# Will this change to a Trainium2 kernel pass its check?

The kernel runs 3 model parts in a row (llama1b, internvit, internlm) on the 8 cores of one Trainium2 chip. It is written with Tile and Bass and kept as a source tree under src/, which a build step joins into one file. The check builds it, runs it in the instruction-level simulator with the race detector on, and compares the outputs with a reference. The source before the change passes.

## The change

~~~diff
--- a/src/common/arena.py
+++ b/src/common/arena.py
@@ -43,8 +43,11 @@
         self.arena, self.ring, self.slot, self.tile = arena, ring, slot, tile
     def __getitem__(self, key):
         return self.tile[key]
-    def give(self):
-        self.arena.weave.give(self.ring, self.slot)
+    def give(self, after=None):
+        if after is None:
+            self.arena.weave.give(self.ring, self.slot)
+        else:
+            self.ring.put(after.landed.time, self.slot)
 class Arena:
     def __init__(self, weave, pool, psum, buffers, fixed):
         self.weave, self.pool, self.psum = weave, pool, psum
--- a/src/common/norm.py
+++ b/src/common/norm.py
@@ -3,6 +3,7 @@
 from src.common.exchange import Exchange
 from src.common.kit import ACT, BF16, CORES, F32, OP, P
 def power(kit, out, x, scale=1.0, bias=0.0):
+    kit.nc.scalar.preload_act_table_set("natural_log_exp_and_others")
     kit.nc.scalar.activation(out, x, ACT.Ln, scale=scale, bias=bias)
     kit.nc.scalar.activation(out, out, ACT.Exp, scale=-0.5)
 def buffers(prefix, width, first, last, blocks, mean, copies=1):
@@ -40,7 +41,7 @@
             s.give()
         yield POOL, 0.1
         self.exchange.send(sums[:], repeat="R p k t -> S (R p) k t")
-        sums.give()
+        sums.give(self.exchange)
         yield self.exchange.landed
         self.rstd = yield from kit.take(self.prefix + "rstd", [P, n], F32)
         total = []
--- a/src/common/output.py
+++ b/src/common/output.py
@@ -2,30 +2,28 @@
 from src.common.exchange import Exchange
 from src.common.kit import BF16, P
 from src.common.matmul import transposes
-def buffers(prefix, m, first, last, copies=2):
-    return {prefix + "nat": (256 * m, first, last, copies)}
+def buffers(prefix, blocks, first, last, copies=4):
+    return {prefix + "nat": (256 * blocks, first, last, copies)}
 class Rows:
-    def __init__(self, kit, prefix, out, m, blocks):
-        self.kit, self.prefix, self.out, self.m = kit, prefix, out, m
-        self.rows = kit.nc.dram_tensor(prefix + "rows", [P * blocks, 1024 * m], BF16)
-        spans = [self.rows[b * P : b * P + P, :].rearrange("p (m r c) -> p m r c", m=m, r=8) for b in range(blocks)]
-        self.exchanges = [Exchange(span) for span in spans]
-    def block(self, y, b):
-        kit, m = self.kit, self.m
-        bank = yield from kit.bank((P, m, P), BF16)
-        nat = yield from kit.take(self.prefix + "nat", [P, m, P])
-        yield PE, mm(P * m)
-        transposes(kit, bank, [y[:, i, b * P : b * P + P] for i in range(m)])
-        yield from kit.copy(nat[:], bank[:], m * P, 2)
+    def __init__(self, kit, prefix, out, parts):
+        self.kit, self.prefix, self.out, self.parts = kit, prefix, out, parts
+        self.rows = kit.nc.dram_tensor(prefix + "rows", list(out.shape), BF16, addr_space="Shared")
+        self.exchanges = {key: Exchange(self.span(self.rows, key).rearrange("(b p) (r c) -> p b r c", p=P, r=8)) for key in parts}
+    def span(self, of, key):
+        at, blocks, half = self.parts[key]
+        return of[at : at + blocks * P, 1024 * half : 1024 * half + 1024]
+    def stage(self, y, key, ready, rank):
+        kit, x, n = self.kit, self.exchanges[key], self.parts[key][1]
+        yield ready
+        bank = yield from kit.bank((P, n, P), BF16)
+        nat = yield from kit.take(self.prefix + "nat", [P, n, P])
+        yield PE, mm(P * n)
+        transposes(kit, bank, [y[:, b * P : b * P + P] for b in range(n)])
+        yield from kit.copy(nat[:], bank[:], n * P, 2)
         bank.give()
         yield POOL, 0.1
-        self.exchanges[b].send(nat[:], repeat="R p m c -> S p m R c")
-        nat.give()
-    def stage(self, y, ready, order):
-        for b in order:
-            yield ready(b)
-            yield from self.block(y, b)
-        for x in self.exchanges:
-            yield x.landed
-        self.kit.nc.sync.dma_start(out=self.out[:, :], in_=self.rows[:, :])
+        x.send(nat[:], repeat="R p b c -> S p b R c")
+        nat.give(x)
+        yield x.landed
+        kit.nc.sync.dma_start(out=self.span(self.out, key), in_=self.span(self.rows, key))
 
--- a/src/internlm/mlp.py
+++ b/src/internlm/mlp.py
@@ -1,4 +1,3 @@
-import concourse.bass as bass
 from src.common import costs
 from src.common.costs import DVE, PE, POOL, mm
 from src.common.exchange import Exchange
@@ -60,10 +59,8 @@
     bank.give()
 def down(kit, halves, hidT, x, place, ex):
     nc = kit.nc
-    rank = nc.tensor.partition_id()
     part = kit.tile("m_part", [T, cfg.D])
-    here = [place[:, bass.ds((7 - rank) * P + n, 512)] for n in (0, 512)]
-    yield from kit.weave.all(RANK, [("lm down", columns(kit, halves[n // 1024], hidT, x, here[n // 512 % 2], part, n)) for n in range(0, cfg.D, 512)])
+    yield from kit.weave.all(RANK, [("lm down", columns(kit, halves[n // 1024], hidT, x, place[:, n % 1024 : n % 1024 + 512], part, n)) for n in range(0, cfg.D, 512)])
     yield POOL, 0.1
     ex["parts"].send(part[:].rearrange("t (s c) -> t s c", s=8), rearrange="R t S c -> S t R c")
     yield ex["parts"].landed
--- a/src/internlm/plan.py
+++ b/src/internlm/plan.py
@@ -8,7 +8,7 @@
     **{f"m_{n}{q}": (QUARTER, W if q == 3 else V, LM, 1) for n in ("gate", "up") for q in range(4)},
     "m_down0": (2 * FB * 1024, LM, LM, 1),
     "m_down1": (2 * FB * 1024, LM, LM, 1),
-    "m_place": (2 * 15 * 128, LM, LM, 1),
+    "m_place": (2 * 8 * 128, LM, LM, 1),
     "m_h_own": (2 * 2 * T, LM, LM, 1),
     "m_h_all": (2 * KB * T, LM, LM, 1),
     "m_silu": (4 * 512, LM, LM, 1),
--- a/src/internlm/run.py
+++ b/src/internlm/run.py
@@ -6,11 +6,12 @@
         yield event
     yield s.last_loads
     halves = [weights.load_down(kit, half) for half in range(2)]
-    place = weights.placement(kit)
+    place = yield from weights.placement(kit)
     ex = mlp.exchanges(kit)
     yield POOL, 2.5
     kit.lm_epochs.open(*ex.values())
     yield s.y1_ready[0]
+    kit.weave.set(s.lm_hidden, 8.0)
     x = s.y1[:, : mlp.T]
     yield from mlp.normed(kit, x, ex)
     out = {}
--- a/src/internlm/weights.py
+++ b/src/internlm/weights.py
@@ -1,3 +1,4 @@
+import concourse.bass as bass
 from src.common.kit import P
 from src.common.stream import Quarters, blocks, rows
 from src.internlm import config as cfg
@@ -13,8 +14,11 @@
     src = rows(kit.ins["internlm_w_down"][:, :])[:, :, 1024 * half : 1024 * half + 1024]
     return Loaded(out, kit.stream.load(out, blocks(out, src)))
 def placement(kit):
-    t = kit.tile("m_place", [P, 15, P])
-    kit.nc.gpsimd.memset(t[:], 0.0)
-    kit.nc.vector.tensor_copy(t[:, 7, :], kit.consts.ident[:])
-    return t[:].rearrange("p a b -> p (a b)")
+    nc = kit.nc
+    out = kit.tile("m_place", [P, 8, P])
+    yield "DVE", 1.5
+    rank = nc.vector.partition_id()
+    nc.vector.memset(out[:], 0.0)
+    nc.vector.tensor_copy(out[:, bass.ds(rank, 1), :], kit.consts.ident[:].unsqueeze(1))
+    return out[:].rearrange("p a b -> p (a b)")
 
--- a/src/internvit/enter.py
+++ b/src/internvit/enter.py
@@ -23,5 +23,5 @@
     c.give()
     yield POOL, 0.1
     h_out.send(h[:], repeat="R p t -> S p R t")
-    h.give()
+    h.give(h_out)
 
--- a/src/internvit/plan.py
+++ b/src/internvit/plan.py
@@ -30,6 +30,6 @@
     **attention.buffers("v_", HEADS, TB, V2, V2, 4),
     **normed("v0_", M, V),
     **normed("v1_", V2, LM),
-    **output.buffers("v_out_", 1, V2, LM),
+    **output.buffers("v_out_", 2, LM, LM),
 }
 
--- a/src/internvit/run.py
+++ b/src/internvit/run.py
@@ -56,6 +56,7 @@
     kit.arena.split([4, 6])
     lm_weights.load_quarters(s.lm_gate_up, [3])
     weave.set(s.last_loads)
-    y1 = y[:].rearrange("p (m t) -> p m t", m=1)
-    yield from s.rows[1].stage(y1, lambda b: done[(b + 1) // 2], range(config.TB))
+    yield s.lm_hidden
+    for i, cols in enumerate(config.SPANS):
+        weave.add(f"output 1 {i}", s.rows[1].stage(y[:, cols], i, done[i], (7,)), (7,))
 
--- a/src/llama1b/attn.py
+++ b/src/llama1b/attn.py
@@ -10,5 +10,5 @@
     yield gather.opened
     yield POOL, 0.1
     gather.send(mix[:], repeat="R p m t -> S p R m t")
-    mix.give()
+    mix.give(gather)
 
--- a/src/llama1b/out_proj.py
+++ b/src/llama1b/out_proj.py
@@ -27,5 +27,5 @@
     stats.give()
     yield POOL, 0.1
     h_all.send(h[:], repeat="R p m t -> S p R m t")
-    h.give()
+    h.give(h_all)
 
--- a/src/llama1b/plan.py
+++ b/src/llama1b/plan.py
@@ -51,6 +51,6 @@
     "l_y": (2 * 2 * T, M, LM, 1),
     **attention.buffers("l_", HEADS, TB, A, B),
     **norm.buffers("l_", N, A, B, 2, False),
-    **output.buffers("l_out_", 2, V2, LM),
+    **output.buffers("l_out_", 2, M, LM),
 }
 
--- a/src/llama1b/run.py
+++ b/src/llama1b/run.py
@@ -14,7 +14,7 @@
         self.y_ready = [[Event() for _ in G] for _ in range(2)]
         self.q_folded, self.kv_folded, self.tables_made, self.vectors_made, self.own_made = (Event() for _ in range(5))
         self.opened_m, self.gate_up_free, self.down_free, self.y1_made, self.last_loads = (Event() for _ in range(5))
-        self.mixed = [Event() for _ in G]
+        self.mixed, self.lm_hidden = [Event() for _ in G], Event()
         self.hid = [{} for _ in G]
 def start(kit):
     nc, s, weave = kit.nc, State(), kit.weave
@@ -81,7 +81,7 @@
     yield from mlp.down(kit, s.down[half], s.hid[g]["hid"], part)
     yield POOL, 0.1
     recv.send(part[:], rearrange="R p S t -> S p R t")
-    part.give()
+    part.give(recv)
     kit.weave.add(f"finish {half} {g}", mlp.finish(kit, s, g, half, recv), rank)
 def second_halves(kit, s):
     for g in G:
@@ -93,7 +93,7 @@
     stat = [received(kit, "l_stat", config.N) for _ in range(3)]
     hs = [Exchange(kit.tile(f"l_h_all{g}", [P, 8, 2, config.N])[:]) for g in range(2)]
     yield POOL, 2.5
-    kit.epochs.open(*mix, *stat[:2], *hs, *s.rows[0].exchanges, *s.rows[1].exchanges)
+    kit.epochs.open(*mix, *stat[:2], *hs, *s.rows[0].exchanges.values(), *s.rows[1].exchanges.values())
     mix.append(Exchange(None))
     hs.append(Exchange(None))
     for g in G:
@@ -115,8 +115,10 @@
     s.recv0 = [Exchange(kit.tile(f"l_recv0{g}", [P, 8, config.N])[:]) for g in G]
     s.recv1 = [Exchange(kit.tile("l_recv1", [P, 8, config.N])[:]) for _ in G]
     weave.set(s.vectors_made)
-    for half in s.y_ready:
-        for event in half:
-            yield event
-    yield from s.rows[0].stage(s.y[:], lambda b: s.y_ready[1][b // 2], range(config.TB))
+    for half in range(2):
+        for g in G:
+            if half or g == 2:
+                yield s.lm_hidden
+            part = s.rows[0].stage(s.y[:, half, config.tokens(g)], (g, half), s.y_ready[half][g], (7,))
+            weave.add(f"output 0 {g} {half}", part, (7,))
 
--- a/src/schedule.py
+++ b/src/schedule.py
@@ -6,6 +6,7 @@
 from src.common.weave import Weave
 from src.internlm import plan as lm_plan
 from src.internlm import run as lm_run
+from src.internvit import config as vit
 from src.internvit import plan as vit_plan
 from src.internvit import run as vit_run
 from src.llama1b import plan
@@ -23,7 +24,10 @@
     kit.epochs, kit.lm_epochs = (Epochs(kit, name, semaphores) for name in ("main", "lm"))
     kit.stream = Stream(kit, 4)
     s = llama_run.start(kit)
-    s.rows = [Rows(kit, "l_out_", kit.outs[0], 2, 6), Rows(kit, "v_out_", kit.outs[1], 1, 5)]
+    s.rows = [
+        Rows(kit, "l_out_", kit.outs[0], {(g, half): (256 * g, 2, half) for g in range(3) for half in range(2)}),
+        Rows(kit, "v_out_", kit.outs[1], {i: (c.start, (c.stop - c.start) // 128, 0) for i, c in enumerate(vit.SPANS)}),
+    ]
     kit.weave.add("loads", llama_run.loads(kit, s), (0,))
     kit.weave.add("llama", llama_run.controller(kit, s), (0,))
     kit.weave.add("vit", vit_run.controller(kit, s), (0,))
~~~

## Review

The change alters when arena slots are given back, adds an activation-table preload, splits the output rows and moves the placement. What do the arena's give and take in src/common/arena.py do with a slot and its ring?

~~~text
$ cat -n src/common/arena.py | sed -n '1,80p'
1	import random
2	from src.common.kit import BF16, F32
3	from src.common.weave import Ring
4	SBUF = 212800
5	BANK = 2048
6	def merge(*tables):
7	    out = {}
8	    for t in tables:
9	        assert not out.keys() & t.keys(), out.keys() & t.keys()
10	        out |= t
11	    return out
12	def pack(buffers, fixed, order):
13	    placed, out = [], {}
14	    def put(name, at):
15	        size, first, last, _ = buffers[name]
16	        placed.append((at, at + size, first, last))
17	        out.setdefault(name, []).append(at)
18	    for name, at in fixed.items():
19	        for one in at if isinstance(at, list) else [at]:
20	            put(name, one)
21	    for name in order:
22	        size, first, last, _ = buffers[name]
23	        busy = sorted((a, b) for a, b, f, l in placed if f <= last and first <= l)
24	        at = 0
25	        for a, b in busy:
26	            if at + size <= a:
27	                break
28	            at = max(at, b)
29	        put(name, at)
30	    return out, max(b for _, b, _, _ in placed)
31	def place(buffers, fixed):
32	    names = [n for n, b in buffers.items() if n not in fixed for _ in range(b[3])]
33	    weight = {n: b[0] * (b[2] - b[1] + 1) for n, b in buffers.items()}
34	    for seed in range(400):
35	        shake = random.Random(seed).random
36	        order = sorted(names, key=lambda n: -weight[n] * (1 + (shake() if seed else 0.0)))
37	        out, top = pack(buffers, fixed, order)
38	        if top <= SBUF:
39	            return out
40	    raise AssertionError(f"the plan does not fit; the last order needs {top} bytes")
41	class Held:
42	    def __init__(self, arena, ring, slot, tile):
43	        self.arena, self.ring, self.slot, self.tile = arena, ring, slot, tile
44	    def __getitem__(self, key):
45	        return self.tile[key]
46	    def give(self):
47	        self.arena.weave.give(self.ring, self.slot)
48	class Arena:
49	    def __init__(self, weave, pool, psum, buffers, fixed):
50	        self.weave, self.pool, self.psum = weave, pool, psum
51	        self.sizes = {n: ((b[0] + 31) // 32 * 32, *b[1:]) for n, b in buffers.items()}
52	        self.at = place(self.sizes, fixed)
53	        self.rings = {n: Ring(at) for n, at in self.at.items()}
54	        self.banks, self.count = {"any": Ring(range(8)), "pair": Ring(())}, 0
55	    def make(self, name, offset, shape, dtype):
56	        size = 4 if dtype == F32 else 2
57	        for s in shape[1:]:
58	            size *= s
59	        assert size <= self.sizes[name][0], (name, size)
60	        self.count += 1
61	        return self.pool.tile(shape, dtype, name=f"{name}_{self.count}", offset=offset)
62	    def tile(self, name, shape, dtype):
63	        return self.make(name, self.rings[name].take(), shape, dtype)
64	    def again(self, name, copy, shape, dtype=BF16):
65	        return self.make(name, self.at[name][copy], shape, dtype)
66	    def take(self, name, shape, dtype):
67	        ring = self.rings[name]
68	        slot = yield ring
69	        return Held(self, ring, slot, self.make(name, slot, shape, dtype))
70	    def pair_up(self, pairs):
71	        for a, b in pairs:
72	            self.banks["any"].move((a, b), self.banks["pair"], [a])
73	    def split(self, firsts):
74	        for a in firsts:
75	            self.banks["pair"].move((a,), self.banks["any"], [a, a + 1])
76	    def bank(self, ring, shape, dtype):
77	        slot = yield self.banks[ring]
78	        self.count += 1
79	        tile = self.psum.tile(shape, dtype, name=f"{ring}_{self.count}", offset=slot * BANK)
80	        return Held(self, self.banks[ring], slot, tile)
~~~

The arena lines show that take waits on a Ring, and that give hands the slot to weave.give at line 47; tiles are made with explicit offsets at line 61. How do Ring, give, set and add in src/common/weave.py handle times, and does Ring have a put with a time first?

~~~text
$ cat -n src/common/weave.py | sed -n '1,80p'
1	from src.common.costs import AFTER
2	class Event:
3	    def __init__(self):
4	        self.time = None
5	class Ring:
6	    def __init__(self, slots, start=0.0):
7	        self.free = [(start, s) for s in slots]
8	        self.moves = {}
9	    def take(self):
10	        self.free.sort(key=lambda x: x[0])
11	        return self.free.pop(0)[1]
12	    def put(self, time, slot):
13	        if slot in self.moves:
14	            self.moves.pop(slot).got(time, slot)
15	        else:
16	            self.free.append((time, slot))
17	    def move(self, slots, to, new):
18	        move = Move(set(slots), to, new)
19	        for s in slots:
20	            self.moves[s] = move
21	        free, self.free = self.free, []
22	        for time, slot in free:
23	            self.put(time, slot)
24	class Move:
25	    def __init__(self, missing, to, new):
26	        self.missing, self.to, self.new, self.time = missing, to, new, 0.0
27	    def got(self, time, slot):
28	        self.missing.discard(slot)
29	        self.time = max(self.time, time)
30	        if not self.missing:
31	            for s in self.new:
32	                self.to.put(self.time, s)
33	class Stream:
34	    def __init__(self, name, stage, rank, at):
35	        self.name, self.stage, self.rank, self.at = name, stage, rank, at
36	        self.wants, self.engine = None, None
37	    def time(self, engines):
38	        w = self.wants
39	        if w is None:
40	            return self.at
41	        if isinstance(w, Event):
42	            return None if w.time is None else max(self.at, w.time)
43	        if isinstance(w, Ring):
44	            return max(self.at, min(t for t, _ in w.free)) if w.free else None
45	        return max(self.at, engines[w[0]])
46	class Weave:
47	    def __init__(self):
48	        self.now, self.streams, self.log = 0.0, [], []
49	        self.engines = {e: 0.0 for e in AFTER}
50	        self.busy = dict.fromkeys(AFTER, 0.0)
51	    def add(self, name, stage, rank):
52	        self.streams.append(Stream(name, stage, rank, self.now))
53	    def set(self, event, after=0.0):
54	        event.time = self.now + after
55	    def give(self, ring, slot):
56	        ring.put(self.now, slot)
57	    def step(self, s, time):
58	        self.now, w, sent = time, s.wants, None
59	        if isinstance(w, Ring):
60	            sent = w.take()
61	        elif isinstance(w, tuple):
62	            engine, cost = w
63	            self.engines[engine] = self.now = time + cost
64	            self.busy[engine] += cost
65	            s.at = self.now + AFTER[engine]
66	        if not isinstance(w, tuple):
67	            s.at = time
68	        try:
69	            s.wants = s.stage.send(sent)
70	        except StopIteration:
71	            self.streams.remove(s)
72	            self.log.append((self.now, s.name))
73	    def sooner(self, costs, shy=()):
74	        shy = dict(shy)
75	        return min(costs.items(), key=lambda c: max(self.now, self.engines[c[0]]) + c[1] + shy.get(c[0], 0.0))
76	    def all(self, rank, stages):
77	        ends = []
78	        for name, stage in stages:
79	            ends.append(Event())
80	            self.add(name, self.then(stage, ends[-1]), rank)
~~~

weave.py shows that times order the issue of work: put at line 12 stores a time and take at line 9 picks the earliest. A put with a None time would break the sort at line 10. Does Exchange.send set landed.time at once, and what do Exchange and Epochs in src/common/exchange.py build out of semaphores?

~~~text
$ cat -n src/common/exchange.py | sed -n '1,80p'
1	from src.common.costs import exchange
2	from src.common.kit import ALL, F32
3	from src.common.weave import Event
4	class Exchange:
5	    def __init__(self, out):
6	        self.out, self.landed, self.opened = out, Event(), Event()
7	        self.kit = self.cc = self.sem = None
8	    def send(self, in_, **pattern):
9	        inc = self.cc.remote_dma_broadcast_einops(self.out, in_, remote_sem=self.sem, **pattern)
10	        self.cc.wait_inc(self.sem, inc, acquire=[self.out])
11	        size = 4 if in_.dtype == F32 else 2
12	        for s in in_.shape:
13	            size *= s
14	        self.kit.weave.set(self.landed, exchange(size if "repeat" in pattern else size / 8))
15	class Semaphores:
16	    def __init__(self, count):
17	        self.count, self.free = count, None
18	    def take(self, cc, n):
19	        if self.free is None:
20	            self.free = list(cc.sems)
21	        out, self.free = self.free[:n], self.free[n:]
22	        assert len(out) == n, "more exchanges than semaphores"
23	        return out
24	class Epochs:
25	    def __init__(self, kit, stream, semaphores):
26	        self.kit, self.stream, self.semaphores = kit, stream, semaphores
27	    def open(self, *exchanges):
28	        outs = [x.out for x in exchanges]
29	        new = self.semaphores.count if self.semaphores.free is None else 0
30	        with self.kit.tc.collective(replica_groups=ALL, shared_outs=outs, sems=new, stream=self.stream) as cc:
31	            cc.wait_entry_barrier(synchronizes=outs)
32	        for x, sem in zip(exchanges, self.semaphores.take(cc, len(exchanges))):
33	            x.kit, x.cc, x.sem = self.kit, cc, sem
34	            self.kit.weave.set(x.opened)
~~~

Exchange.send sets landed in the same step, so its time is set before a later give(after). One semaphore per exchange comes from a counted list. What does src/schedule.py pass as the semaphore count, and where are plans and fixed offsets merged?

~~~text
$ cat -n src/schedule.py | sed -n '1,60p'
1	from src.common import consts, vectors
2	from src.common.arena import Arena, merge
3	from src.common.exchange import Epochs, Semaphores
4	from src.common.output import Rows
5	from src.common.stream import Stream
6	from src.common.weave import Weave
7	from src.internlm import plan as lm_plan
8	from src.internlm import run as lm_run
9	from src.internvit import plan as vit_plan
10	from src.internvit import run as vit_run
11	from src.llama1b import plan
12	from src.llama1b import run as llama_run
13	def run(kit):
14	    buffers = merge(consts.BUFFERS, vectors.BUFFERS, plan.BUFFERS, vit_plan.BUFFERS, lm_plan.BUFFERS)
15	    fixed = {**plan.FIXED, **lm_plan.FIXED}
16	    with kit.tc.tile_pool(name="arena", bufs=1) as pool, kit.tc.psum_pool(name="banks", bufs=1) as psum:
17	        kit.weave = Weave()
18	        kit.arena = Arena(kit.weave, pool, psum, buffers, fixed)
19	        with kit.tc.manual_schedule():
20	            stages(kit)
21	def stages(kit):
22	    semaphores = Semaphores(52)
23	    kit.epochs, kit.lm_epochs = (Epochs(kit, name, semaphores) for name in ("main", "lm"))
24	    kit.stream = Stream(kit, 4)
25	    s = llama_run.start(kit)
26	    s.rows = [Rows(kit, "l_out_", kit.outs[0], 2, 6), Rows(kit, "v_out_", kit.outs[1], 1, 5)]
27	    kit.weave.add("loads", llama_run.loads(kit, s), (0,))
28	    kit.weave.add("llama", llama_run.controller(kit, s), (0,))
29	    kit.weave.add("vit", vit_run.controller(kit, s), (0,))
30	    kit.weave.add("lm", lm_run.controller(kit, s), (0,))
31	    kit.weave.run()
~~~

schedule.py gives 52 semaphores and two epoch streams, main and lm, under a manual schedule. The old Rows make 6 and 5 exchanges. In src/llama1b/run.py, where is the epoch opened, and what precedes the output rows?

~~~text
$ cat -n src/llama1b/run.py | sed -n '60,125p'
60	    for g in G:
61	        yield s.projected[g]
62	    kit.vec.add_own("lm_g_m", ins["internlm_g_m"])
63	    vit.add_vectors(kit.vec, ins)
64	    s.down = [weights.load_down(kit, half) for half in range(2)]
65	def own(kit, s, nat):
66	    yield s.turned[1]
67	    yield from enter.turn_own(kit, nat, s.x_own)
68	    yield from kit.vec.finish()
69	def mlps(kit, s, hs):
70	    for g in G:
71	        if g == 1:
72	            yield s.out_done[2]
73	        yield from mlp.hidden(kit, g, s.gu, hs[g], s.hid[g])
74	        kit.weave.set(s.hidden_done[g])
75	        if g == 0:
76	            yield s.opened_m
77	        yield from half_down(kit, s, g, 0, s.recv0[g], (1, 3, g))
78	    kit.weave.set(s.gate_up_free)
79	def half_down(kit, s, g, half, recv, rank):
80	    part = yield from kit.take("l_part", [P, 8, config.N])
81	    yield from mlp.down(kit, s.down[half], s.hid[g]["hid"], part)
82	    yield POOL, 0.1
83	    recv.send(part[:], rearrange="R p S t -> S p R t")
84	    part.give()
85	    kit.weave.add(f"finish {half} {g}", mlp.finish(kit, s, g, half, recv), rank)
86	def second_halves(kit, s):
87	    for g in G:
88	        yield from half_down(kit, s, g, 1, s.recv1[g], (8, g))
89	    kit.weave.set(s.down_free)
90	def controller(kit, s):
91	    weave = kit.weave
92	    mix = [Exchange(kit.tile("l_mix_all", [P, 8, 2, config.N])[:]) for _ in range(2)]
93	    stat = [received(kit, "l_stat", config.N) for _ in range(3)]
94	    hs = [Exchange(kit.tile(f"l_h_all{g}", [P, 8, 2, config.N])[:]) for g in range(2)]
95	    yield POOL, 2.5
96	    kit.epochs.open(*mix, *stat[:2], *hs, *s.rows[0].exchanges, *s.rows[1].exchanges)
97	    mix.append(Exchange(None))
98	    hs.append(Exchange(None))
99	    for g in G:
100	        weave.add(f"attn {g}", attn.stage(kit, s, g, mix[g]), (2, g))
101	        weave.add(f"out {g}", weave.then(out_proj.stage(kit, s, g, mix[g], stat[g], hs[g]), s.out_done[g]), (1, g))
102	    weave.add("mlps", mlps(kit, s, hs), (5,))
103	    yield s.projected[2]
104	    kit.arena.pair_up([(4, 5), (6, 7)])
105	    yield s.out_done[0]
106	    yield s.out_done[1]
107	    mix[2].out = kit.arena.again("l_mix_all", 0, [P, 8, 2, config.N])[:]
108	    hs[2].out = kit.tile("l_h_all2", [P, 8, 2, config.N])[:]
109	    yield POOL, 2.5
110	    kit.epochs.open(mix[2], stat[2], hs[2])
111	    yield s.out_done[2]
112	    kit.arena.split([4, 6])
113	    yield from kit.vec.finish()
114	    s.y = kit.tile("l_y", [P, 2, config.T])
115	    s.recv0 = [Exchange(kit.tile(f"l_recv0{g}", [P, 8, config.N])[:]) for g in G]
116	    s.recv1 = [Exchange(kit.tile("l_recv1", [P, 8, config.N])[:]) for _ in G]
117	    weave.set(s.vectors_made)
118	    for half in s.y_ready:
119	        for event in half:
120	            yield event
121	    yield from s.rows[0].stage(s.y[:], lambda b: s.y_ready[1][b // 2], range(config.TB))
~~~

Lines 96 and 110 open the epochs on the main stream; output rows were sent at line 121 after the wait on every y_ready event. New hazards: output slots live in phase M, and half-0 sends interleave with other POOL work. In src/llama1b/plan.py, who lies in M, V2 and LM?

~~~text
$ cat -n src/llama1b/plan.py | sed -n '1,60p'
1	from src.common import attention, norm, output
2	from src.common.sections import A, B, LM, M, M2, START, V, V2
3	from src.llama1b.config import FB, HEADS, KB, N, T, TB
4	QUARTER = 2 * KB * 1024 // 4
5	FIXED = {f"l_{n}{q}": at + q * QUARTER for n, at in (("gate", 0), ("up", 32768)) for q in range(4)}
6	FIXED |= {"l_down0": 65536, "l_down1": 81920, "l_x": [32768 + QUARTER + 4096 * i for i in range(6)]}
7	BUFFERS = {
8	    **{f"l_gate{q}": (QUARTER, START, M2, 1) for q in range(4)},
9	    **{f"l_up{q}": (QUARTER, A if q else START, M2, 1) for q in range(4)},
10	    "l_down0": (2 * FB * 1024, B, V, 1),
11	    "l_down1": (2 * FB * 1024, B, V2, 1),
12	    "l_wq": (2 * KB * 256, START, A, 1),
13	    "l_wk": (2 * KB * 64, START, START, 1),
14	    "l_wv": (2 * KB * 64, START, START, 1),
15	    "l_wkv": (2 * KB * 128, START, A, 1),
16	    "l_wo": (2 * KB * 256, START, B, 1),
17	    "l_g_a": (2 * KB, START, START, 1),
18	    "l_gain": (4 * KB, START, A, 1),
19	    "l_x": (4096, START, START, 6),
20	    "l_row": (8, START, A, 6),
21	    "l_diag": (4 * 128, START, A, 2),
22	    "l_turned": (4 * N, START, A, 2),
23	    "l_hT": (2 * KB * N, START, A, 2),
24	    "l_square": (2 * KB * 128, START, A, 1),
25	    "l_nat": (2 * TB * 256, START, START, 1),
26	    "l_tab": (2 * T, START, A, 2),
27	    "l_tab_nat": (2 * TB * 128, START, START, 2),
28	    "l_x_own": (2 * 2 * T, START, B, 1),
29	    "l_raw": (2 * N, START, A, 3),
30	    "l_turn": (4 * N, START, A, 4),
31	    "l_q": (2 * HEADS * T, START, B, 1),
32	    "l_k": (2 * T, START, B, 1),
33	    "l_v": (2 * T, START, B, 1),
34	    "l_mix": (2 * 2 * N, A, B, 2),
35	    "l_mix_all": (2 * KB * N, START, B, 2),
36	    "l_x_mid": (4 * 2 * T, START, V2, 1),
37	    "l_h_own": (2 * 2 * N, A, B, 2),
38	    "l_stat": (4 * N, START, B, 3),
39	    "l_h_all0": (2 * KB * N, START, M, 1),
40	    "l_h_all1": (2 * KB * N, START, M, 1),
41	    "l_h_all2": (2 * KB * N, B, M2, 1),
42	    "l_hid0": (2 * FB * N, A, V2, 1),
43	    "l_hid1": (2 * FB * N, M, V2, 1),
44	    "l_hid2": (2 * FB * N, M, V2, 1),
45	    "l_silu": (4 * N, A, M2, 2),
46	    "l_part": (2 * 8 * N, M, V2, 2),
47	    "l_recv00": (2 * 8 * N, M, M2, 1),
48	    "l_recv01": (2 * 8 * N, M, M2, 1),
49	    "l_recv02": (2 * 8 * N, M, V, 1),
50	    "l_recv1": (2 * 8 * N, M, V2, 3),
51	    "l_y": (2 * 2 * T, M, LM, 1),
52	    **attention.buffers("l_", HEADS, TB, A, B),
53	    **norm.buffers("l_", N, A, B, 2, False),
54	    **output.buffers("l_out_", 2, V2, LM),
55	}
~~~

The plan shows l_part, l_hid, l_recv1 and l_x_mid lasting to V2, and l_out_ would now begin in M, after tiles that end in B. Hazards: m_place written by DVE in LM over older tiles, and v_out_ beginning in LM. When does src/internvit/run.py set last_loads, against V2 work?

~~~text
$ cat -n src/internvit/run.py | sed -n '1,65p'
1	from src.common.costs import POOL
2	from src.common.exchange import Exchange
3	from src.common.kit import F32, P
4	from src.common.weave import Event
5	from src.internlm import weights as lm_weights
6	from src.internvit import attn, config, enter, mlp, out_proj, qkv, weights
7	from src.llama1b import run as llama_run
8	SPANS = range(len(config.SPANS))
9	def after(events, stage):
10	    for event in events:
11	        yield event
12	    yield from stage
13	def controller(kit, s):
14	    weave = kit.weave
15	    yield s.vectors_made
16	    x = s.y[:, 0, 128:]
17	    stats, hs = enter.exchanges(kit, "v0_")
18	    yield POOL, 2.5
19	    kit.epochs.open(*s.recv0, *s.recv1, *stats, *hs)
20	    weave.set(s.opened_m)
21	    for i in SPANS:
22	        weave.add(f"v enter {i}", after([s.y_ready[0][i]], enter.stage(kit, "v0_", ("g_a", "b_a"), x, i, stats[i], hs[i])), (1, i))
23	    yield s.hidden_done[1]
24	    w = weights.load(kit, "qkvo")
25	    yield s.gate_up_free
26	    s.lm_gate_up = lm_weights.gate_up(kit)
27	    lm_weights.load_quarters(s.lm_gate_up, range(3))
28	    qkv_t = qkv.prepare(kit)
29	    projected = [Event() for _ in SPANS]
30	    for i in SPANS:
31	        weave.add(f"v qkv {i}", weave.then(qkv.stage(kit, i, hs[i], w, qkv_t), projected[i]), (2, i))
32	    weave.add("l second halves", llama_run.second_halves(kit, s), (8,))
33	    yield projected[2]
34	    kit.arena.pair_up([(4, 5), (6, 7)])
35	    w |= weights.load(kit, ("up", "down"))
36	    mix = kit.tile("v_mix", [P, 1, config.T])
37	    mixes = [Exchange(kit.tile(f"v_mix_all{i}", [P, config.KB, config.width(i)])[:]) for i in SPANS]
38	    stats, hs = enter.exchanges(kit, "v1_")
39	    recv = [Exchange(kit.tile(f"v_recv{i}", [P, 8, config.width(i)])[:]) for i in SPANS]
40	    attended = [Event() for _ in SPANS]
41	    for i in SPANS:
42	        weave.add(f"v attn {i}", weave.then(attn.stage(kit, i, qkv_t, projected, mix, mixes[i]), attended[i]), (2, i))
43	    yield POOL, 2.5
44	    kit.epochs.open(*mixes, *stats, *hs, *recv)
45	    x_mid, y = kit.tile("v_x_mid", [P, config.T], F32), kit.tile("v_y", [P, config.T])
46	    done = [Event() for _ in SPANS]
47	    s.y1, s.y1_ready = y, done
48	    over = attended + s.y_ready[1]
49	    for i in SPANS:
50	        weave.add(f"v out {i}", out_proj.stage(kit, i, w, mixes[i], x, x_mid, stats[i], hs[i], s.mixed[i]), (1, i))
51	        one = mlp.stage(kit, i, (3, i), w, hs[i], x_mid, y, recv[i], done[i])
52	        weave.add(f"v mlp {i}", after(over, one) if i else one, (3, i))
53	    weave.set(s.y1_made)
54	    for event in over + [s.down_free]:
55	        yield event
56	    kit.arena.split([4, 6])
57	    lm_weights.load_quarters(s.lm_gate_up, [3])
58	    weave.set(s.last_loads)
59	    y1 = y[:].rearrange("p (m t) -> p m t", m=1)
60	    yield from s.rows[1].stage(y1, lambda b: done[(b + 1) // 2], range(config.TB))
~~~

vit/run.py line 60 shows done indexed by (b + 1) // 2, and lines 54 to 58 put last_loads after down_free and all of y_ready[1]. New hazard: two cores of a pair may both write and read one rows buffer. Which lines of lib/concourse say how race detection or remote writes treat one Shared buffer that both cores of a pair write?

~~~text
$ grep -rnE '(pair-shared|pair-Shared|Shared HBM|shared_hbm|Shared DRAM|SharedRdMirror).*(race|write|rd|detector|remote|RDMA|mirror|order|core)|(race|writes?|remote|RDMA|mirror).*(pair-shared|pair-Shared|Shared HBM|Shared DRAM)' lib/concourse
(library or docs, not printed)
~~~

The grep pointed to bass_interp.py lines 1283, 1701 to 1782 and 1847 for one buffer per pair with accesses mirrored to the sibling's detector. Lines 1701 and 1782 hold the mirror record and its replay. Do the messages there carry a received remote write to both cores of a pair?

~~~text
$ cat -n lib/concourse/bass_interp.py | sed -n '1698,1777p'
(library or docs, not printed)
~~~

Lines 1701 to 1722 show a pair_write_number on a mirrored landing where the receiving core has its own landing as well, so a Shared write that reaches both siblings is likely a known case. Which lines say whether each sibling's own semaphore then proves both landings, or whether a race is reported?

~~~text
$ grep -rnE '[pP]air[_ -]write' lib/concourse
(library or docs, not printed)
~~~

The hits pointed to race_detector.pyi lines 218 to 264, with on_sibling_pair_write_landing at line 261. What do those lines say proves a pair write landed for a core that waited only on its own semaphore?

~~~text
$ cat -n lib/concourse/race_detector.pyi | sed -n '208,285p'
(library or docs, not printed)
~~~

The stub gives on_sibling_pair_write_landing an arrival proof per landing, so a Shared landing is likely provable by either sibling; the body was not shown. The heaviest open point is the Shared landing. What does the replay docstring at bass_interp.py line 1782 say of a numbered pair write?

~~~text
$ cat -n lib/concourse/bass_interp.py | sed -n '1778,1812p'
(library or docs, not printed)
~~~

The replay docstring names, for a numbered record, a sibling landing whose write also lands on the replaying core, so the simulator has a case for it; those lines did not show what proof it demands, and that point stays open. The other hazards weigh less on the lines read, though ACT preload and engine order were not opened. Does the changed kernel pass the check?

## Verdict

1. Slots: give(after) stores landed.time instead of now. Exchange.send sets it (exchange.py line 14) before each changed give, and Ring.put (weave.py line 12) accepts it, so a slot returns later than before.
2. Memory: l_out_ nat now spans M to LM. It is taken once l_y exists, as l_y itself starts in M. v_out_ nat starts in LM, after lm_hidden, hence after last_loads, which follows down_free and y_ready[1] (vit/run.py lines 48 to 58). place (arena.py line 31) repacks by phase and refuses an overflow; whether it fits is likely but not computed.
3. Semaphores: one per exchange from 52. The rows need 6 plus one per span, where 6 plus 5 were opened before.
4. Order: lm_hidden is set after y1_ready[0], which needs neither output stage, so Weave has no circle there. The queues behind the earlier sends were not opened.
5. Placement: the identity now sits at block rank instead of a window shifted by 7 - rank, which selects the same columns. Tile likely orders PE behind the DVE writes.
6. The Ln and Exp table preload was not opened; it likely changes no value.
7. Heaviest: Shared rows are one buffer per pair, and both siblings land there. wait_inc takes the exchange's own semaphore (exchange.py line 10). bass_interp.py lines 1720 and 1782 have a numbered pair write, which is likely the case here and likely accepts either landing of equal data. Open, but weighed as safe.

Forecast: passes.

## The check

~~~text
tile_stack_llama1b_internvit_internlm.py: 39 modules, 1581 lines
Relative error of output 0 in the simulator: 4.234e-03
Relative error of output 1 in the simulator: 5.154e-03
Relative error of output 2 in the simulator: 6.706e-03
1 passed
~~~

## What the pass rests on

The check passed, so the open Shared landing did not fire, though the pass does not show why. The parts now start one by one, and stage in output.py has a ready argument. Which lines of src set y_ready and done, and which write the tiles s.y and y before them?

~~~text
$ grep -rnE 'y_ready|s\.y\b|s\.y\[|set\(done|done\)|yield ready|, y, |y\[:' src
src/internvit/mlp.py:19:def stage(kit, span, rank, w, h, x_mid, y, recv, done):
src/internvit/mlp.py:36:    nc.vector.tensor_add(y[:, cols], t[:], x_mid[:, cols])
src/internvit/mlp.py:39:    kit.weave.set(done)
src/internvit/run.py:16:    x = s.y[:, 0, 128:]
src/internvit/run.py:22:        weave.add(f"v enter {i}", after([s.y_ready[0][i]], enter.stage(kit, "v0_", ("g_a", "b_a"), x, i, stats[i], hs[i])), (1, i))
src/internvit/run.py:48:    over = attended + s.y_ready[1]
src/internvit/run.py:51:        one = mlp.stage(kit, i, (3, i), w, hs[i], x_mid, y, recv[i], done[i])
src/internvit/run.py:61:        weave.add(f"output 1 {i}", s.rows[1].stage(y[:, cols], i, done[i], (7,)), (7,))
src/common/output.py:15:    def stage(self, y, key, ready, rank):
src/common/output.py:17:        yield ready
src/common/output.py:21:        transposes(kit, bank, [y[:, b * P : b * P + P] for b in range(n)])
src/build.py:185:            if x not in begun and (x in m.strong or not any(needs(x, y, set()) for y in begun - set(order))):
src/llama1b/mlp.py:53:    kit.nc.vector.tensor_add(s.y[:, half, cols], bank[:, :N], s.x_mid[:, half, cols])
src/llama1b/mlp.py:55:    kit.weave.set(s.y_ready[half][g])
src/llama1b/run.py:14:        self.y_ready = [[Event() for _ in G] for _ in range(2)]
src/llama1b/run.py:114:    s.y = kit.tile("l_y", [P, 2, config.T])
src/llama1b/run.py:122:            part = s.rows[0].stage(s.y[:, half, config.tokens(g)], (g, half), s.y_ready[half][g], (7,))
~~~

The grep shows yield ready at output.py line 17 ahead of the transposes at line 21, y_ready set at llama1b/mlp.py line 55 after the add at 53, and done at internvit/mlp.py line 39 after 36. In lib/concourse, which lines say where a read before any write of a tile is reported?

~~~text
$ grep -rnE '(before|without) (any|being|a|it is) ?(write|written)|never written|unwritten|uninitialized' lib/concourse/tile_rust.pyi
(nothing)
~~~

The grep of tile_rust.pyi printed nothing, so where such a read is reported was not shown. In bass_interp.py, which lines raise for uninitialized bytes or for bytes that conflict with another tensor, at the run rather than at the build?

~~~text
$ grep -rnE '[Uu]ninitialized|potentially conflicting|unwritten' lib/concourse/bass_interp.py
(nothing)
~~~

bass_interp.py printed no line on uninitialized reads, so whether the build or the run reports one stays open. The wait picked is yield ready at output.py line 17, with the add at llama1b/mlp.py line 53 and the transposes at output.py line 21 as its two sides. Does the kernel fail by reading l_y before it is written?

The yield ready at output.py line 17 holds each part's transposes back until the event that mlp.finish or the vit mlp stage sets after its tensor_add into y. Without this wait the first llama part is issued right after l_y is made, ahead of the add at llama1b/mlp.py line 53. Its transposes on PE then read bytes of SBUF that l_y has not written, and the later add likely only waits behind that read.

~~~diff
--- a/src/common/output.py
+++ b/src/common/output.py
@@ -14,7 +14,6 @@
         return of[at : at + blocks * P, 1024 * half : 1024 * half + 1024]
     def stage(self, y, key, ready, rank):
         kit, x, n = self.kit, self.exchanges[key], self.parts[key][1]
-        yield ready
         bank = yield from kit.bank((P, n, P), BF16)
         nat = yield from kit.take(self.prefix + "nat", [P, n, P])
         yield PE, mm(P * n)
~~~

The check should fail with a bad read: a PE transpose reads bytes of l_y that are uninitialized or potentially conflicting with an older tile at that offset, likely in the simulator run and not as a RaceCondition.

~~~text
tile_stack_llama1b_internvit_internlm.py: 39 modules, 1580 lines
E   concourse.bass_interp.WorkerFailure: Worker process crashed during simulation: 1 (exit code 1), 2 (exit code 1), 3 (exit code 1), 4 (exit code 1), 5 (exit code 1), 6 (exit code 1), 7 (exit code 1), 8 (exit code 1)
E   Worker 1 raised RuntimeError: This instruction reads v_y_459_3143, but l_recv01_301_1688, which shares some of its bytes, wrote some of them last. On the chip the read gets l_recv01_301_1688's data there. This simulation keeps the two tensors in separate arrays, so it would get what v_y_459_3143's own array holds. (A tensor has an array of its own if a remote DMA names it and the run has two or more worker processes, if it is not an internal tile, and always under BASS_SIM_TILE_ARENA=0.) To read v_y_459_3143's data, move the write of l_recv01_301_1688 after this read. To read l_recv01_301_1688's data, read it through l_recv01_301_1688. If the kernel does not use those bytes, read only the part that v_y_459_3143 wrote, or write them through v_y_459_3143 first.
E   caused by RuntimeError: in instruction I-7134: OpDebugInfo(OpDebugInfoData { op_name: None, tensorizer_id: None, filename: Some("tile_stack_llama1b_internvit_internlm.py"), lineno: Some(277), bass_funcname: Some("common_matmul__transposes"), kernel_name: Some("test_tile_stack_llama1b_internvit_internlm:timed_kernel"), 
E   (The other workers' errors are in this exception's `raised`, and on stderr.)
1 failed
~~~

## Why

In the changed kernel, `yield ready` in `src/common/output.py` holds each part's transposes back until `y_ready[half][g]` (`src/llama1b/mlp.py`) or `done` (`src/internvit/mlp.py`) is set, and each is set after the `tensor_add` into `l_y` or `v_y`. With only that line removed, worker 1 reported that an instruction of `transposes` read `v_y` where `l_recv01` had last written some of its bytes. The runs do not isolate the Shared rows, the later slot returns, the table preload or the new placement.

The forecast for the removal slipped in naming `l_y`: the printed error names `v_y`.

Here, versions whose output transposes were issued after the event that follows their part's add passed, and the version without that wait failed at a read of `v_y`.

Read before the verdict: src/common/arena.py:1-80, src/common/weave.py:1-80, src/common/exchange.py:1-80, src/schedule.py:1-60, src/llama1b/run.py:60-125, src/llama1b/plan.py:1-60, src/internvit/run.py:1-65, lib/concourse/bass_interp.py:1698-1777, lib/concourse/race_detector.pyi:208-285, lib/concourse/bass_interp.py:1778-1812.
